# Will this change to a Trainium2 kernel pass its check?

The kernel runs 4 model parts in a row (deberta, vae, musicgen, opt350) on the 8 cores of one Trainium2 chip. It is written with Tile and Bass and kept as a source tree under src/, which a build step joins into one file. The check builds it, runs it in the instruction-level simulator with the race detector on, and compares the outputs with a reference. The source before the change passes.

## The change

~~~diff
--- a/src/common/norm.py
+++ b/src/common/norm.py
@@ -15,13 +15,15 @@
     nc.vector.tensor_scalar(out=out, in0=square, scalar1=1.0 / channels, scalar2=eps, op0=ALU.mult, op1=ALU.add)
     kit.tables.use_ln(nc.scalar.activation(out=out, in_=out, func=ACT.Ln))
     nc.scalar.activation(out=out, in_=out, func=ACT.Exp, scale=-0.5)
-def layer_norm(kit, v, vb, eps, rstd_name, banks):
+def layer_norm(kit, v, vb, eps, rstd_name, banks, work=None):
     nc = kit.nc
     _, kt, n = v.shape
     total = means(kit, vb, banks[0])
     center(kit, v, v, total, slice(0, kt), kt * P)
     nc.scalar.activation(out=vb, in_=v, func=ACT.Square)
     square, rstd = means(kit, vb, banks[1]), kit.new(rstd_name, [n], F32)
+    if work is not None:
+        work(kit)
     inverse_root(kit, rstd[:], square[:], eps, kt * P)
     nc.vector.tensor_tensor(out=v, in0=v, in1=over_tiles(rstd[:], kt), op=ALU.mult)
 def affine(kit, outs, z, params, gain, bias):
--- a/src/deberta/finish.py
+++ b/src/deberta/finish.py
@@ -2,10 +2,10 @@
 from src.common.norm import affine, layer_norm
 from src.common.pe import turn
 from src.deberta import config as c
-def run(kit):
+def run(kit, work):
     nc, par = kit.nc, kit.d_params
     v, vb = kit.kept["d_sum"], kit.kept["d_sumb"]
-    layer_norm(kit, v[:], vb[:], c.EPS, "d_rstd", (0, 1))
+    layer_norm(kit, v[:], vb[:], c.EPS, "d_rstd", (0, 1), work)
     y0T = kit.sb("y0T", [c.KT, c.OWN])
     affine(kit, [y0T], v, par, "g_m", "b_m")
 def by_rows(kit):
--- a/src/musicgen/attend.py
+++ b/src/musicgen/attend.py
@@ -60,21 +60,22 @@
         for m in range(4):
             at = (half + m) * P
             last = chain(nc, acc[:, m, :], [(kit.kept[w][:, r, at : at + P], every[:, r, :]) for r in range(8)])
-            if at == 0:
+            if at == 0 and w == "m_wco":
                 kit.stream.hold(last)
         nc.vector.tensor_tensor(out=x[:, tiles, :], in0=acc[:], in1=x[:, tiles, :], op=ALU.add)
         nc.scalar.copy(xb[:, tiles, :], x[:, tiles, :])
     return x, xb
-def self_attention(kit, *meanwhile):
+def self_attention(kit, work, *meanwhile):
     nc, odd, x, bias = kit.nc, kit.kept["y1odd"], kit.sb("m_x", [c.KT, P], F32), kit.kept["m_bias"]
     cb, sq, rstd = centered(kit, odd, odd)
     qT, kT, v, column = kit.sb("m_qT", [P]), kit.sb("m_kT", [P]), kit.sb("m_v", [P]), kit.sb("m_rcol", [1], F32)
-    q, k = product(kit, "m_wq", cb, 0), product(kit, "m_wk", cb, 1)
+    q, k = product(kit, "m_wq", cb, 5), product(kit, "m_wk", cb, 6)
     spread_root(kit, sq, rstd)
     acc = kit.arena.bank(2, [P + 1], F32, "v")
     chain(nc, acc[:, P : P + 1], [(sq[:, i, :], kit.consts.ones[:, 0:1]) for i in range(4)])
     inverse_root(kit, column[:], acc[:, P : P + 1], c.EPS, 4 * P)
     chain(nc, acc[:, :P], [(cb[:, i % 4, :], kit.kept["m_wv"][:, i, :]) for i in range(c.KT)])
+    work(kit)
     finished(kit, qT, q, rstd, bias[:, 0:1], 0.125)
     finished(kit, kT, k, rstd, bias[:, 1:2], 1.0)
     nc.scalar.activation(out=v[:], in_=acc[:, :P], func=ACT.Copy, scale=column[:])
--- a/src/musicgen/loads.py
+++ b/src/musicgen/loads.py
@@ -15,14 +15,15 @@
         matrix(kit, f"m_w{n}", f"musicgen_w_{n}", c.MT, 128)
     for n in ("q", "k", "v", "cq"):
         matrix(kit, f"m_w{n}", f"musicgen_w_{n}", c.KT, 128)
-    matrix(kit, "m_wo", "musicgen_w_o", c.KT, c.D)
+    matrix(kit, "m_wup", "musicgen_w_up", c.KT, c.HID)
     mask = kit.sb("m_mask", [P], F32)
     kit.nc.gpsimd.memset(mask[:], 0.0)
     kit.nc.gpsimd.affine_select(out=mask[:], in_=mask[:], pattern=[[-1, P]], compare_op=ALU.is_ge, fill=c.MASKED, base=0, channel_multiplier=1)
 def second(kit):
+    matrix(kit, "m_wo", "musicgen_w_o", c.KT, c.D)
+def third(kit):
     matrix(kit, "m_wco", "musicgen_w_co", c.KT, c.D)
-def third(kit):
-    matrix(kit, "m_wup", "musicgen_w_up", c.KT, c.HID)
+def fourth(kit):
     matrix(kit, "m_wdn", "musicgen_w_down", 32, 128)
 def source(kit):
     nc = kit.nc
@@ -37,10 +38,10 @@
     chain(nc, acc[:, 1, :], [(memT[:, k, :], kit.kept["m_wcv"][:, k, :]) for k in range(c.MT)])
     nc.vector.tensor_copy(keys[:], acc[:, 0, :])
     nc.vector.tensor_copy(values[:], acc[:, 1, :])
-def fold(kit):
-    nc, par, bank = kit.nc, kit.m_params, kit.arena.bank
+def biases(kit):
+    nc, par = kit.nc, kit.m_params
     b, bias = kit.sb("m_b16", [3, c.KT]), kit.sb("m_bias", [8], F32)
-    acc = bank(4, [8], F32, "bias")
+    acc = kit.arena.bank(7, [8], F32, "bias")
     for i, n in enumerate(("b_a", "b_c", "b_m")):
         nc.vector.tensor_copy(b[:, i, :], par.cols_of(n))
     for col, (w, at, norm) in enumerate((("q", 0, 0), ("k", 0, 0), ("v", 0, 0), ("cq", 0, 1), *(("up", m * P, 2) for m in range(4)))):
@@ -48,8 +49,9 @@
     nc.vector.tensor_copy(bias[:], acc[:])
     for col in (0, 3):
         nc.vector.tensor_scalar(out=bias[:, col : col + 1], in0=bias[:, col : col + 1], scalar1=0.125, scalar2=None, op0=ALU.mult)
+def gains(kit):
     for w, gain in (("q", "g_a"), ("k", "g_a"), ("v", "g_a"), ("cq", "g_c"), ("up", "g_m")):
         for k in range(c.KT):
             tile = kit.kept[f"m_w{w}"][:, k, :]
-            nc.vector.tensor_scalar(out=tile, in0=tile, scalar1=par.col(gain, k), scalar2=None, op0=ALU.mult)
+            kit.nc.gpsimd.tensor_scalar(out=tile, in0=tile, scalar1=kit.m_params.col(gain, k), scalar2=None, op0=ALU.mult)
 
--- a/src/musicgen/plan.py
+++ b/src/musicgen/plan.py
@@ -6,19 +6,19 @@
     span("m_cols", 4 * 48, "d_tokens", "v_attend"),
     span("m_mask", 512, "d_feed", "m_self"),
     *(span(f"m_w{n}", HEADS, "d_feed", "m_self") for n in "qkv"),
-    span("m_wo", c.KT * ALL, "d_feed", "m_cross"),
+    span("m_wo", c.KT * ALL, "v_conv1", "m_cross"),
     span("m_wcq", HEADS, "d_feed", "m_cross"),
-    span("m_wck", 2 * c.MT * 128, "d_feed", "v_conv2"),
-    span("m_wcv", 2 * c.MT * 128, "d_feed", "v_conv2"),
-    span("m_mem", 2 * c.MEM, "d_feed", "v_conv2"),
-    span("m_memT", 2 * c.MEM, "v_conv2", "v_conv2"),
-    span("m_ckT", 256, "v_conv2", "m_cross"),
-    span("m_cv", 256, "v_conv2", "m_cross"),
-    span("m_wco", c.KT * ALL, "v_conv1", "m_feed"),
-    span("m_wup", 2 * c.KT * c.HID, "v_conv2", "m_feed"),
-    span("m_wdn", 2 * 32 * 128, "v_conv2", "o_merge"),
-    span("m_b16", 64, "v_conv1", "v_attend"),
-    span("m_bias", 32, "v_conv1", "m_feed"),
+    span("m_wck", 2 * c.MT * 128, "d_feed", "m_self"),
+    span("m_wcv", 2 * c.MT * 128, "d_feed", "m_self"),
+    span("m_mem", 2 * c.MEM, "d_feed", "m_self"),
+    span("m_memT", 2 * c.MEM, "m_self", "m_self"),
+    span("m_ckT", 256, "m_self", "m_cross"),
+    span("m_cv", 256, "m_self", "m_cross"),
+    span("m_wco", c.KT * ALL, "v_conv2", "m_feed"),
+    span("m_wup", 2 * c.KT * c.HID, "d_feed", "m_feed"),
+    span("m_wdn", 2 * 32 * 128, "v_attend", "o_merge"),
+    span("m_b16", 64, "d_finish", "v_conv1"),
+    span("m_bias", 32, "d_finish", "m_feed"),
     span("m_x", 2 * ALL, "m_self", "o_merge"),
     span("m_xb", ALL, "m_cross", "m_feed"),
     span("m_c", ALL, "m_self", "m_feed"),
--- a/src/schedule.py
+++ b/src/schedule.py
@@ -38,24 +38,28 @@
     for params in (kit.v_params, kit.m_params, kit.o_params):
         params.turn(7)
 def by_hand(kit):
-    d_finish.run(kit)
-    v_conv.first(kit, v_fold.turn_query_key)
+    d_finish.run(kit, m_loads.biases)
+    v_conv.first(kit, v_fold.wait_1, v_fold.normed_1, v_fold.conv_1)
     m_loads.second(kit)
-    v_conv.second(kit, v_fold.query_key, m_loads.source)
+    v_conv.second(kit, v_fold.wait_2, v_fold.normed_2, v_fold.conv_2)
     m_loads.third(kit)
-    v_mix.run(kit, d_finish.by_rows, v_fold.value_out, m_loads.fold)
+    v_mix.run(kit, v_fold.wait_3, d_finish.by_rows)
     d_finish.send(kit)
     o_loads.first(kit)
+    m_loads.fourth(kit)
     v_attend.run(kit)
-    mixes = m_attend.self_attention(kit, v_finish.run, o_loads.zero_blocks)
+    mixes = m_attend.self_attention(kit, own_output, m_loads.source, o_loads.zero_blocks)
+    mixes = m_attend.cross_attention(kit, mixes, first_cache)
     o_loads.second(kit)
-    mixes = m_attend.cross_attention(kit, mixes, first_cache)
     m_feed.run(kit, mixes, second_cache)
     m_finish.hand_over(kit)
     o_attend.run(kit)
     o_merge.run(kit, m_feed.rest, m_finish.output)
     o_feed.run(kit)
     o_finish.run(kit)
+def own_output(kit):
+    v_attend.own(kit)
+    v_finish.run(kit)
 def first_cache(kit):
     o_loads.turn_cache(kit, 0, 12)
 def second_cache(kit):
@@ -74,6 +78,7 @@
         ):
             step(kit)
         engine = mybir.EngineType
+        m_loads.gains(kit)
         with tc.manual_schedule(engines={engine.PE, engine.DVE, engine.Activation}):
             by_hand(kit)
 
--- a/src/vae/attend.py
+++ b/src/vae/attend.py
@@ -37,7 +37,7 @@
     kit.nc.scalar.copy(pT[:, 4:8, TILES[t]], acc[:, 4:8, :])
 def run(kit):
     nc, bank, vec = kit.nc, kit.arena.bank, kit.kept["v_vec"]
-    hq, x2 = kit.kept["v_hq"], kit.kept["v_x2"]
+    hq = kit.kept["v_hq"]
     qk, row, line = kit.sb("v_qk", [c.CT, Q]), kit.sb("v_row", [Q]), bank(0, [Q], F32, "row")
     chain(nc, line[:1, :], [(kit.kept["v_u"][:, k : k + 1], hq[:, k, :]) for k in range(c.CT)])
     nc.vector.tensor_scalar(out=row[:1, :], in0=line[:1, :], scalar1=vec[:1, 3, 0:1], scalar2=None, op0=ALU.add)
@@ -67,9 +67,13 @@
             at = (2 * half + m) * P
             chain(nc, acc[:, m, :], [(kit.kept["v_hr"][:, t, at : at + P], pT[:, t, :]) for t in range(8)])
         (nc.scalar.copy if half else nc.vector.tensor_copy)(ph[:, 2 * half : 2 * half + 2, :], acc[:])
-    odd, y1T, xb = kit.sb("y1odd", [c.CT, P]), kit.sb("y1T", [c.CT, P]), kit.kept["v_x2all"][:].rearrange("p k r i -> p k (r i)")
     accs = through(kit, kit.kept["v_wvo"], ph, (0, 1))
-    for out, res, cols in ((odd, xb[:, :, c.ODD], TILES[0]), (y1T, x2, TILES[1])):
-        for k in range(c.CT):
-            nc.vector.scalar_tensor_tensor(out=out[:, k, :], in0=accs[k // 2][:, k % 2, cols], scalar=vec[:, 2, k : k + 1], in1=res[:, k, :], op0=ALU.add, op1=ALU.add)
+    residual(kit, kit.sb("y1odd", [c.CT, P]), accs, kit.kept["v_x2all"][:].rearrange("p k r i -> p k (r i)")[:, :, c.ODD], TILES[0])
+    kit.kept["v_accs"] = accs
+def own(kit):
+    residual(kit, kit.sb("y1T", [c.CT, P]), kit.kept["v_accs"], kit.kept["v_x2"], TILES[1])
+def residual(kit, out, accs, res, cols):
+    for k in range(c.CT):
+        kit.nc.vector.scalar_tensor_tensor(out=out[:, k, :], in0=accs[k // 2][:, k % 2, cols], scalar=kit.kept["v_vec"][:, 2, k : k + 1],
+                                           in1=res[:, k, :], op0=ALU.add, op1=ALU.add)
 
--- a/src/vae/conv.py
+++ b/src/vae/conv.py
@@ -1,14 +1,14 @@
 from src.common.kit import ACT, ALU, F32, P
 from src.vae import config as c
 from src.vae.group import scale_shift, silu_wide, statistics
-def spread(kit, x, meanwhile):
+def spread(kit, x, work):
     pay, every = statistics(kit, x), kit.sb("v_all", [8, c.CT, 2], F32)
     kit.exchange.gather(every[: c.GROUPS], pay[: c.GROUPS], "R p c i -> S p R c i")
-    for work in meanwhile:
-        work(kit)
+    work(kit)
     return every
-def convolve(kit, x, w, n, scale, shift, edge):
+def convolve(kit, x, w, n, scale, shift, edge, work):
     accs = [kit.arena.bank(1 + m, [n], F32, "conv") for m in range(c.CT)]
+    work(kit)
     for k in range(c.CT):
         h = silu_wide(kit, x, k, scale, shift, edge)
         for m in range(c.CT):
@@ -16,22 +16,24 @@
                 kit.nc.tensor.matmul(accs[m][:], lhsT=w[:, j, k, m * P : m * P + P], rhs=h[:, j : j + n],
                                      start=k == j == 0, stop=k == c.CT - 1 and j == c.TAPS - 1)
     return accs
-def first(kit, *meanwhile):
+def first(kit, wait, normed, conv):
     nc, par, x = kit.nc, kit.v_params, kit.kept["y0T"][:, 0 : c.CT, :]
     bias = kit.sb("v_b1", [c.CT], F32)
     nc.vector.tensor_tensor(out=bias[:], in0=par.cols_of("b_c1c"), in1=par.cols_of("time"), op=ALU.add)
-    every = spread(kit, x[:, :, c.FIRST], meanwhile)
-    accs = convolve(kit, x[:, :, c.WIDE], kit.kept["v_w1"], 130, *scale_shift(kit, every, "g_r1", "b_r1"), 2)
+    every = spread(kit, x[:, :, c.FIRST], wait)
+    accs = convolve(kit, x[:, :, c.WIDE], kit.kept["v_w1"], 130, *scale_shift(kit, every, "g_r1", "b_r1"), 2, normed)
+    conv(kit)
     y = kit.sb("v_y", [c.CT, 130], F32)
     for m in range(c.CT):
         if m % 2:
             nc.scalar.activation(out=y[:, m, :], in_=accs[m][:], func=ACT.Identity, bias=bias[:, m : m + 1])
         else:
             nc.vector.tensor_scalar(out=y[:, m, :], in0=accs[m][:], scalar1=bias[:, m : m + 1], scalar2=None, op0=ALU.add)
-def second(kit, *meanwhile):
+def second(kit, wait, normed, conv):
     nc, par, y = kit.nc, kit.v_params, kit.kept["v_y"]
-    every = spread(kit, y[:, :, 1:129], meanwhile)
-    accs = convolve(kit, y, kit.kept["v_w2"], P, *scale_shift(kit, every, "g_r2", "b_r2"), 1)
+    every = spread(kit, y[:, :, 1:129], wait)
+    accs = convolve(kit, y, kit.kept["v_w2"], P, *scale_shift(kit, every, "g_r2", "b_r2"), 1, normed)
+    conv(kit)
     x, x2, x2b = kit.kept["y0T"], kit.sb("v_x2", [c.CT, P], F32), kit.sb("v_x2b", [c.CT, P])
     for m in range(c.CT):
         nc.vector.scalar_tensor_tensor(out=x2[:, m, :], in0=accs[m][:], scalar=par.col("b_c2c", m), in1=x[:, m, c.FIRST], op0=ALU.add, op1=ALU.add)
--- a/src/vae/fold.py
+++ b/src/vae/fold.py
@@ -1,45 +1,59 @@
 from src.common.kit import ALU, BF16, F32, P
 from src.common.pe import Evac, chain, turn
 from src.vae import config as c
-BANKS = (5, 6)
-def query_key(kit):
-    evac = Evac(kit, "av")
-    product(kit, kit.sb("v_wqk", [c.CT, c.C]), kit.kept["v_wqT"], kit.kept["v_wkT"], evac)
-    vectors(kit, ((kit.kept["v_wkT"], 0, 0), (kit.kept["v_wqT"], 1, 1)))
-    acc, out = kit.arena.bank(BANKS[1], [1], F32, "bb"), kit.kept["v_vec"]
-    b = kit.kept["v_bias"]
-    chain(kit.nc, acc[:1, :], [(b[:, 0, k : k + 1], b[:, 1, k : k + 1]) for k in range(c.CT)])
-    kit.nc.vector.tensor_copy(out[:1, 3, 0:1], acc[:1, :])
-    kit.nc.vector.tensor_copy(kit.sb("v_u", [c.CT])[:], out[:, 1, :])
-def value_out(kit):
-    turned(kit, "v")
-    product(kit, kit.sb("v_wvo", [c.CT, c.C]), kit.kept["v_wvT"], kit.kept["v_wo"], Evac(kit, "av"))
-    vectors(kit, ((kit.kept["v_wo"], 2, 2),))
-    out = kit.kept["v_vec"]
-    kit.nc.vector.tensor_tensor(out=out[:, 2, :], in0=out[:, 2, :], in1=kit.v_params.cols_of("b_o"), op=ALU.add)
-def turn_query_key(kit):
+BANKS = (5, 6, 7, 5)
+PARTS = {"v_wqk": ("v_wqT", "v_wkT"), "v_wvo": ("v_wvT", "v_wo")}
+def biases(kit):
     b = kit.sb("v_bias", [4, c.CT])
     for i, n in enumerate(("b_q", "b_k", "b_v")):
         kit.nc.vector.tensor_copy(b[:, i, :], kit.v_params.cols_of(n))
-    turned(kit, "q")
-    turned(kit, "k")
-def vectors(kit, which):
-    b, out = kit.kept["v_bias"], kit.sb("v_vec", [4, c.CT], F32)
-    for w, col, to in which:
-        acc = kit.arena.bank(BANKS[0], [c.CT], F32, "vec")
-        for m in range(c.CT):
-            chain(kit.nc, acc[:, m : m + 1], [(w[:, k, m * P : m * P + P], b[:, col, k : k + 1]) for k in range(c.CT)])
-        kit.nc.vector.tensor_copy(out[:, to, :], acc[:])
 def turned(kit, n):
     w, wT, evac = kit.kept[f"v_w{n}"], kit.sb(f"v_w{n}T", [c.CT, c.C]), Evac(kit, "av")
     for o in range(c.CT):
-        acc = kit.arena.bank(BANKS[o % 2], [c.CT, P], BF16, "wT")
+        acc = kit.arena.bank(6 + o % 2, [c.CT, P], BF16, "wT")
         for k in range(c.CT):
             turn(kit, acc[:, k, :], w[:, k, o * P : o * P + P])
         evac.copy(wT[:, o, :], acc[:].rearrange("p k c -> p (k c)"))
-def product(kit, out, aT, b, evac):
-    for m in range(c.CT):
-        acc = kit.arena.bank(BANKS[m % 2], [c.C], F32, "ww")
+def start(kit, name, rows):
+    aT, b = (kit.kept[n] for n in PARTS[name])
+    for m in rows:
+        kit.kept[name, m] = acc = kit.arena.bank(BANKS[m], [c.C], F32, "ww")
         chain(kit.nc, acc[:], [(aT[:, k, m * P : m * P + P], b[:, k, :]) for k in range(c.CT)])
-        evac.copy(out[:, m, :], acc[:])
+def end(kit, name, rows):
+    out = kit.sb(name, [c.CT, c.C])
+    for m in rows:
+        (kit.nc.vector.tensor_copy if m % 2 else kit.nc.scalar.copy)(out[:, m, :], kit.kept[name, m][:])
+def vectors(kit):
+    nc, b, out = kit.nc, kit.kept["v_bias"], kit.sb("v_vec", [4, c.CT], F32)
+    acc = kit.arena.bank(6, [4, c.CT], F32, "vec")
+    for i, (w, col) in enumerate((("v_wkT", 0), ("v_wqT", 1), ("v_wo", 2))):
+        for m in range(c.CT):
+            chain(nc, acc[:, i, m : m + 1], [(kit.kept[w][:, k, m * P : m * P + P], b[:, col, k : k + 1]) for k in range(c.CT)])
+    chain(nc, acc[:1, 3, 0:1], [(b[:, 0, k : k + 1], b[:, 1, k : k + 1]) for k in range(c.CT)])
+    nc.vector.tensor_copy(out[:, 0:3, :], acc[:, 0:3, :])
+    nc.vector.tensor_copy(out[:1, 3, 0:1], acc[:1, 3, 0:1])
+    nc.vector.tensor_tensor(out=out[:, 2, :], in0=out[:, 2, :], in1=kit.v_params.cols_of("b_o"), op=ALU.add)
+    nc.vector.tensor_copy(kit.sb("v_u", [c.CT])[:], out[:, 1, :])
+def wait_1(kit):
+    biases(kit)
+    turned(kit, "q")
+    turned(kit, "k")
+def normed_1(kit):
+    start(kit, "v_wqk", (0, 1))
+def conv_1(kit):
+    start(kit, "v_wqk", (2,))
+def wait_2(kit):
+    end(kit, "v_wqk", (0, 1, 2))
+    start(kit, "v_wqk", (3,))
+    turned(kit, "v")
+    end(kit, "v_wqk", (3,))
+def normed_2(kit):
+    start(kit, "v_wvo", (0, 1))
+def conv_2(kit):
+    start(kit, "v_wvo", (2,))
+def wait_3(kit):
+    end(kit, "v_wvo", (0, 1, 2))
+    start(kit, "v_wvo", (3,))
+    vectors(kit)
+    end(kit, "v_wvo", (3,))
 
--- a/src/vae/plan.py
+++ b/src/vae/plan.py
@@ -11,7 +11,7 @@
     span("v_wqk", W, "v_conv1", "v_attend"),
     span("v_wvo", W, "v_conv1", "v_attend"),
     span("v_bias", 32, "v_conv1", "v_conv2"),
-    span("v_vec", 64, "v_conv1", "v_attend"),
+    span("v_vec", 64, "v_conv1", "m_self"),
     span("v_u", 32, "v_conv1", "v_attend"),
     span("v_stat", 4 * 4 * 6, "v_conv1", "v_mix"),
     span("v_mv", 4 * 4 * 2, "v_conv1", "v_mix"),
@@ -22,7 +22,7 @@
     span("v_total", 32, "v_conv1", "v_mix"),
     span("v_h", 2 * 4 * 132, "v_conv1", "v_conv2"),
     span("v_y", 4 * 4 * 130, "v_conv1", "v_conv2"),
-    span("v_x2", 4 * c.C, "v_conv2", "v_attend"),
+    span("v_x2", 4 * c.C, "v_conv2", "m_self"),
     span("v_x2b", 2 * c.C, "v_conv2", "v_mix"),
     span("v_x2all", 8 * 2 * c.C, "d_feed", "v_attend"),
     span("v_hT", 8 * 2 * c.C, "v_mix", "v_attend"),
@@ -36,7 +36,7 @@
     span("v_p1", 2 * c.N, "v_attend", "v_attend"),
     span("v_pT", 4 * c.N, "v_attend", "v_attend"),
     span("v_ph", 4 * c.C, "v_attend", "v_attend"),
-    span("y1T", 2 * c.C, "v_attend", "m_self"),
+    span("y1T", 2 * c.C, "m_self", "m_self"),
     span("y1odd", 2 * c.C, "v_attend", "m_self"),
     span("y1in", 2 * 7 * c.C, "m_self", "m_cross"),
     span("y1rows", 2 * c.C, "m_self", "m_cross"),
~~~

## Review

The diff changes lifetimes in src/musicgen/plan.py and src/vae/plan.py, for example those of m_wo, m_bias and v_vec; v_bias keeps its span. Where are span, the phase names and the arena's bank defined, and which code consumes a tile's first and last phase?

~~~text
$ grep -rnE 'def span|def bank|def sb\(|def new\(|PHASES|phases|def hold|def matrix|def gather|d_finish"|v_bias|"m_self"' src
src/opt350/plan.py:11:    span("o_kT", 2 * c.B * 129, "m_self", "o_attend"),
src/opt350/plan.py:16:    span("o_qb", 2 * c.B * c.PAIRS, "m_self", "o_attend"),
src/deberta/plan.py:4:    span("d_rows", 256, "start", "d_finish"),
src/deberta/plan.py:5:    span("d_cols", 4 * 66, "start", "d_finish"),
src/deberta/plan.py:11:    span("d_own", 2 * c.KT * c.OWN, "d_project", "d_finish"),
src/deberta/plan.py:31:    span("d_sum", 4 * c.KT * c.OWN, "d_merge", "d_finish"),
src/deberta/plan.py:32:    span("d_sumb", 2 * c.KT * c.OWN, "d_merge", "d_finish"),
src/deberta/plan.py:33:    span("d_rstd", 4 * c.OWN, "d_merge", "d_finish"),
src/deberta/plan.py:37:    span("y0T", 2 * c.KT * c.OWN, "d_finish", "v_conv2"),
src/musicgen/plan.py:5:    span("m_rows", 256, "d_tokens", "m_self"),
src/musicgen/plan.py:7:    span("m_mask", 512, "d_feed", "m_self"),
src/musicgen/plan.py:8:    *(span(f"m_w{n}", HEADS, "d_feed", "m_self") for n in "qkv"),
src/musicgen/plan.py:22:    span("m_x", 2 * ALL, "m_self", "o_merge"),
src/musicgen/plan.py:24:    span("m_c", ALL, "m_self", "m_feed"),
src/musicgen/plan.py:25:    span("m_sq", ALL, "m_self", "m_feed"),
src/musicgen/plan.py:26:    span("m_rstd", 512, "m_self", "m_feed"),
src/musicgen/plan.py:27:    span("m_rcol", 32, "m_self", "m_self"),
src/musicgen/plan.py:28:    span("m_qT", 256, "m_self", "m_cross"),
src/musicgen/plan.py:29:    span("m_kT", 256, "m_self", "m_self"),
src/musicgen/plan.py:30:    span("m_v", 256, "m_self", "m_self"),
src/musicgen/plan.py:31:    span("m_s", 1024, "m_self", "m_cross"),
src/musicgen/plan.py:32:    span("m_p", 512, "m_self", "m_cross"),
src/musicgen/plan.py:33:    span("m_pT", 512, "m_self", "m_cross"),
src/musicgen/plan.py:34:    span("m_small", 32, "m_self", "m_cross"),
src/musicgen/plan.py:35:    span("m_mix", 256, "m_self", "m_feed"),
src/musicgen/plan.py:40:    span("m_hidall_l", 64 * 24, "m_self", "m_feed"),
src/musicgen/plan.py:41:    span("m_hidall_r", 64 * 104, "m_self", "o_merge"),
src/musicgen/plan.py:45:    span("o_in", 2 * 8 * 24, "m_self", "o_merge"),
src/musicgen/loads.py:8:def matrix(kit, tile, name, kt, n):
src/vae/plan.py:13:    span("v_bias", 32, "v_conv1", "v_conv2"),
src/vae/plan.py:39:    span("y1T", 2 * c.C, "v_attend", "m_self"),
src/vae/plan.py:40:    span("y1odd", 2 * c.C, "v_attend", "m_self"),
src/vae/plan.py:41:    span("y1in", 2 * 7 * c.C, "m_self", "m_cross"),
src/vae/plan.py:42:    span("y1rows", 2 * c.C, "m_self", "m_cross"),
src/vae/fold.py:10:    b = kit.kept["v_bias"]
src/vae/fold.py:21:    b = kit.sb("v_bias", [4, c.CT])
src/vae/fold.py:27:    b, out = kit.kept["v_bias"], kit.sb("v_vec", [4, c.CT], F32)
src/common/stages.py:2:    "start", "d_tokens", "d_project", "d_attend", "d_merge", "d_feed", "d_finish",
src/common/stages.py:4:    "m_self", "m_cross", "m_feed", "o_attend", "o_merge", "o_feed", "o_finish", "end",
src/common/stages.py:7:def span(name, size, first, last):
(46 lines in all)
~~~

The grep placed matrix in src/musicgen/loads.py line 8 and the stage list in src/common/stages.py; its 40 lines showed neither the arena's bank nor the reader of first and last. The diff splits fold into biases and gains: in src/musicgen/loads.py, do the bias products read the same weight tiles that gains scales in place, and in which order?

~~~text
$ cat -n src/musicgen/loads.py | sed -n '1,56p'
1	from src.common.kit import ALU, BF16, F32, P
2	from src.common.params import Params
3	from src.common.pe import chain, turn
4	from src.musicgen import config as c
5	def params(kit):
6	    rows = [(n, [(0, kit.ins[f"musicgen_{n}"])], 8) for n in ("g_a", "b_a", "g_c", "b_c", "g_m", "b_m")]
7	    kit.m_params = Params(kit, "m", rows, kit.nc.gpsimd)
8	def matrix(kit, tile, name, kt, n):
9	    w = kit.sb(tile, [kt, n])
10	    kit.stream.load(w, (w[:], kit.ins[name].rearrange("(k p) n -> p k n", p=P)))
11	def first(kit):
12	    mem = kit.sb("m_mem", [c.MEM])
13	    kit.stream.load(mem, (mem[:], kit.ins["musicgen_mem"][:, :]))
14	    for n in ("ck", "cv"):
15	        matrix(kit, f"m_w{n}", f"musicgen_w_{n}", c.MT, 128)
16	    for n in ("q", "k", "v", "cq"):
17	        matrix(kit, f"m_w{n}", f"musicgen_w_{n}", c.KT, 128)
18	    matrix(kit, "m_wo", "musicgen_w_o", c.KT, c.D)
19	    mask = kit.sb("m_mask", [P], F32)
20	    kit.nc.gpsimd.memset(mask[:], 0.0)
21	    kit.nc.gpsimd.affine_select(out=mask[:], in_=mask[:], pattern=[[-1, P]], compare_op=ALU.is_ge, fill=c.MASKED, base=0, channel_multiplier=1)
22	def second(kit):
23	    matrix(kit, "m_wco", "musicgen_w_co", c.KT, c.D)
24	def third(kit):
25	    matrix(kit, "m_wup", "musicgen_w_up", c.KT, c.HID)
26	    matrix(kit, "m_wdn", "musicgen_w_down", 32, 128)
27	def source(kit):
28	    nc = kit.nc
29	    mem, memT = kit.kept["m_mem"], kit.sb("m_memT", [c.MT, P])
30	    acc = kit.arena.bank(6, [c.MT, P], BF16, "memT")
31	    for k in range(c.MT):
32	        turn(kit, acc[:, k, :], mem[:, k * P : k * P + P])
33	    nc.scalar.copy(memT[:], acc[:])
34	    keys, values = kit.sb("m_ckT", [P]), kit.sb("m_cv", [P])
35	    acc = kit.arena.bank(7, [2, P], F32, "src")
36	    chain(nc, acc[:, 0, :], [(kit.kept["m_wck"][:, k, :], memT[:, k, :]) for k in range(c.MT)])
37	    chain(nc, acc[:, 1, :], [(memT[:, k, :], kit.kept["m_wcv"][:, k, :]) for k in range(c.MT)])
38	    nc.vector.tensor_copy(keys[:], acc[:, 0, :])
39	    nc.vector.tensor_copy(values[:], acc[:, 1, :])
40	def fold(kit):
41	    nc, par, bank = kit.nc, kit.m_params, kit.arena.bank
42	    b, bias = kit.sb("m_b16", [3, c.KT]), kit.sb("m_bias", [8], F32)
43	    acc = bank(4, [8], F32, "bias")
44	    for i, n in enumerate(("b_a", "b_c", "b_m")):
45	        nc.vector.tensor_copy(b[:, i, :], par.cols_of(n))
46	    for col, (w, at, norm) in enumerate((("q", 0, 0), ("k", 0, 0), ("v", 0, 0), ("cq", 0, 1), *(("up", m * P, 2) for m in range(4)))):
47	        chain(nc, acc[:, col : col + 1], [(kit.kept[f"m_w{w}"][:, k, at : at + P], b[:, norm, k : k + 1]) for k in range(c.KT)])
48	    nc.vector.tensor_copy(bias[:], acc[:])
49	    for col in (0, 3):
50	        nc.vector.tensor_scalar(out=bias[:, col : col + 1], in0=bias[:, col : col + 1], scalar1=0.125, scalar2=None, op0=ALU.mult)
51	    for w, gain in (("q", "g_a"), ("k", "g_a"), ("v", "g_a"), ("cq", "g_c"), ("up", "g_m")):
52	        for k in range(c.KT):
53	            tile = kit.kept[f"m_w{w}"][:, k, :]
54	            nc.vector.tensor_scalar(out=tile, in0=tile, scalar1=par.col(gain, k), scalar2=None, op0=ALU.mult)
~~~

The first grep named the stages in src/common/stages.py, and the diff puts m_loads.gains ahead of the manual_schedule block. In src/schedule.py, which steps stand before that block, and does the emission order put gains before or after the bias products that d_finish.run now calls?

~~~text
$ cat -n src/schedule.py | sed -n '1,80p'
1	from contextlib import ExitStack
2	from concourse import mybir
3	from src.common import consts
4	from src.common.arena import Arena
5	from src.common.exchange import Exchange
6	from src.common.kit import Kit
7	from src.common.stream import Stream
8	from src.common.tables import Tables
9	from src.deberta import attend as d_attend
10	from src.deberta import feed as d_feed
11	from src.deberta import finish as d_finish
12	from src.deberta import loads as d_loads
13	from src.deberta import merge as d_merge
14	from src.deberta import plan as d_plan
15	from src.deberta import project as d_project
16	from src.deberta import tokens as d_tokens
17	from src.musicgen import attend as m_attend
18	from src.musicgen import feed as m_feed
19	from src.musicgen import finish as m_finish
20	from src.musicgen import loads as m_loads
21	from src.musicgen import plan as m_plan
22	from src.opt350 import attend as o_attend
23	from src.opt350 import feed as o_feed
24	from src.opt350 import finish as o_finish
25	from src.opt350 import loads as o_loads
26	from src.opt350 import merge as o_merge
27	from src.opt350 import plan as o_plan
28	from src.vae import attend as v_attend
29	from src.vae import conv as v_conv
30	from src.vae import finish as v_finish
31	from src.vae import fold as v_fold
32	from src.vae import loads as v_loads
33	from src.vae import mix as v_mix
34	from src.vae import plan as v_plan
35	def late_consts(kit):
36	    kit.consts.later(kit)
37	def turn_params(kit):
38	    for params in (kit.v_params, kit.m_params, kit.o_params):
39	        params.turn(7)
40	def by_hand(kit):
41	    d_finish.run(kit)
42	    v_conv.first(kit, v_fold.turn_query_key)
43	    m_loads.second(kit)
44	    v_conv.second(kit, v_fold.query_key, m_loads.source)
45	    m_loads.third(kit)
46	    v_mix.run(kit, d_finish.by_rows, v_fold.value_out, m_loads.fold)
47	    d_finish.send(kit)
48	    o_loads.first(kit)
49	    v_attend.run(kit)
50	    mixes = m_attend.self_attention(kit, v_finish.run, o_loads.zero_blocks)
51	    o_loads.second(kit)
52	    mixes = m_attend.cross_attention(kit, mixes, first_cache)
53	    m_feed.run(kit, mixes, second_cache)
54	    m_finish.hand_over(kit)
55	    o_attend.run(kit)
56	    o_merge.run(kit, m_feed.rest, m_finish.output)
57	    o_feed.run(kit)
58	    o_finish.run(kit)
59	def first_cache(kit):
60	    o_loads.turn_cache(kit, 0, 12)
61	def second_cache(kit):
62	    o_loads.turn_cache(kit, 12, 24)
63	def run(tc, ins, outs):
64	    with ExitStack() as stack:
65	        kit = Kit(tc, ins, outs)
66	        kit.arena = Arena(tc, stack, consts.PLAN + d_plan.PLAN + v_plan.PLAN + m_plan.PLAN + o_plan.PLAN)
67	        kit.stream, kit.exchange = Stream(kit), Exchange(kit)
68	        kit.tables = Tables(kit)
69	        kit.tables.ln_exp()
70	        kit.consts = consts.Consts(kit)
71	        for step in (
72	            d_loads.early, d_tokens.run, d_loads.columns, d_loads.late, late_consts, v_loads.params, m_loads.params, o_loads.params,
73	            d_project.run, d_attend.run, d_merge.run, v_loads.weights, m_loads.first, d_feed.run, turn_params,
74	        ):
75	            step(kit)
76	        engine = mybir.EngineType
77	        with tc.manual_schedule(engines={engine.PE, engine.DVE, engine.Activation}):
78	            by_hand(kit)
~~~

Lines 46 to 54 of src/musicgen/loads.py read m_wq, m_wk, m_wv, m_wcq and m_wup for the biases before scaling them; the diff places gains before by_hand, so that order reverses. Open hazards: that order, shared banks 5 to 7 and 2, memory spans, and the stream. Which src lines take each bank?

~~~text
$ grep -rnE 'bank\(|BANKS|banks|\.hold\(' src
src/opt350/feed.py:8:    acc = kit.arena.bank(1, [4, 32], F32, "up")
src/opt350/feed.py:13:    acc = kit.arena.bank(2, [c.B], F32, "down")
src/opt350/merge.py:19:    acc = kit.arena.bank(0, [8, c.B], F32, "o")
src/opt350/finish.py:9:    y, rows, acc = kit.sb("y3T", [8, c.B]), kit.sb("y3rows", [c.D]), kit.arena.bank(0, [8, P], BF16, "y3")
src/opt350/loads.py:26:        acc = kit.arena.bank(6 + b // 4 % 2, [4, P], BF16, "kT")
src/opt350/attend.py:16:    new = bank(0, [2, 32], F32, "qk")
src/opt350/attend.py:22:    vnew, acc = kit.sb("o_vnew", [P]), bank(1, [P], F32, "vnew")
src/opt350/attend.py:26:    score, small = bank(2, [129], F32, "score"), kit.sb("o_small", [4], F32)
src/opt350/attend.py:34:    turned, pT, diag = bank(3, [c.PAIRS], BF16, "pT"), kit.sb("o_pT", [c.PAIRS]), kit.sb("o_diag", [c.PAIRS])
src/opt350/attend.py:38:    mix, acc = kit.sb("o_mix", [c.B]), bank(1, [c.PAIRS], F32, "mix")
src/deberta/tokens.py:9:        acc = kit.arena.bank(i % 4, [c.KT, P], BF16, "xT")
src/deberta/feed.py:9:        acc = kit.arena.bank(m % 4, [c.OWN], F32, "up")
src/deberta/feed.py:15:        acc = kit.arena.bank(4 + m % 4, [c.OWN], F32, "down")
src/deberta/project.py:12:        acc = bank(4 + i, [512], F32, "k")
src/deberta/project.py:16:        acc = bank((7, 4, 5)[i], [512], F32, "q")
src/deberta/project.py:31:        acc = kit.arena.bank((6, 7, 4)[i // 4], [4, P], F32, "v")
src/deberta/merge.py:12:        acc = kit.arena.bank(m % 4, [c.OWN], F32, "o")
src/deberta/merge.py:15:            kit.stream.hold(last)
src/deberta/finish.py:14:        n, acc = cols.stop - cols.start, kit.arena.bank(5 + i, [c.KT, P], BF16, "y0")
src/deberta/attend.py:16:        score=bank(0, [2 * c.T], F32, "score"), turned=[bank(5, [5, P], BF16, "pT"), bank(6, [5, P], BF16, "pT")], acc=bank(7, [4, P], F32, "mix"),
src/deberta/attend.py:26:        acc = kit.arena.bank(bank, [len(jobs_), P], BF16, "mixT")
src/musicgen/feed.py:20:    acc = kit.arena.bank(bank, [4, n], F32, "up")
src/musicgen/feed.py:36:    acc = kit.arena.bank(bank, [cols.stop - cols.start], F32, "down")
src/musicgen/finish.py:9:    rows, acc = kit.sb("y2rows", [P]), kit.arena.bank(4, [P], BF16, "y2")
src/musicgen/loads.py:30:    acc = kit.arena.bank(6, [c.MT, P], BF16, "memT")
src/musicgen/loads.py:35:    acc = kit.arena.bank(7, [2, P], F32, "src")
src/musicgen/loads.py:43:    acc = bank(4, [8], F32, "bias")
src/musicgen/attend.py:18:    acc, kt = kit.arena.bank(bank, [P], F32, "wc"), cb.shape[1]
src/musicgen/attend.py:28:    score = [bank(b, [P], F32, "score") for b in (1, 2)]
src/musicgen/attend.py:39:    turned, out = bank(0, [2, P], BF16, "pT"), bank(4, [P], F32, "mix")
src/musicgen/attend.py:59:        acc, tiles = kit.arena.bank(1 + half // 4, [4, P], F32, "o"), slice(half, half + 4)
src/musicgen/attend.py:64:                kit.stream.hold(last)
src/musicgen/attend.py:74:    acc = kit.arena.bank(2, [P + 1], F32, "v")
src/vae/mix.py:21:    kit.stream.hold(last)
src/vae/mix.py:25:        acc = kit.arena.bank(6 + t % 2, [c.CT, P], BF16, "hr")
src/vae/conv.py:11:    accs = [kit.arena.bank(1 + m, [n], F32, "conv") for m in range(c.CT)]
src/vae/fold.py:4:BANKS = (5, 6)
src/vae/fold.py:9:    acc, out = kit.arena.bank(BANKS[1], [1], F32, "bb"), kit.kept["v_vec"]
src/vae/fold.py:29:        acc = kit.arena.bank(BANKS[0], [c.CT], F32, "vec")
src/vae/fold.py:36:        acc = kit.arena.bank(BANKS[o % 2], [c.CT, P], BF16, "wT")
(60 lines in all)
~~~

The schedule listing showed m_loads.first and turn_params before the block and d_finish.run as the first step in it, so gains precedes the biases in emission. The schedule also imports Arena from src.common.arena. How does that file turn a span into bytes?

~~~text
$ cat -n src/common/arena.py | sed -n '1,80p'
1	from concourse import mybir
2	from src.common.kit import P
3	SBUF_BYTES = 207 * 1024
4	BANK = 2048
5	ALIGN = 64
6	def place(entries, capacity=SBUF_BYTES):
7	    offsets, done = {}, []
8	    for name, size, first, last in sorted(entries, key=lambda e: (-e[1] * (e[3] - e[2] + 1), e[0])):
9	        size = -(-size // ALIGN) * ALIGN
10	        at = 0
11	        for o, s in sorted((o, s) for o, s, f, l in done if f <= last and first <= l):
12	            if at + size <= o:
13	                break
14	            at = max(at, o + s)
15	        if at + size > capacity:
16	            raise ValueError(f"arena: {name} ({size} bytes, stages {first} to {last}) ends at {at + size}")
17	        offsets[name] = at
18	        done.append((at, size, first, last))
19	    return offsets
20	class Arena:
21	    def __init__(self, tc, stack, entries):
22	        self.sizes = {e[0]: e[1] for e in entries}
23	        assert len(self.sizes) == len(entries), "arena: a name is planned twice"
24	        self.offsets = place(entries)
25	        self.pool = stack.enter_context(tc.sbuf_pool(name="arena", bufs=1))
26	        self.banks = stack.enter_context(tc.psum_pool(name="banks", bufs=1))
27	        self.serial = 0
28	    def sbuf(self, name, shape, dtype):
29	        base = name if name in self.offsets else name.split("#")[0]
30	        self.serial += 1
31	        return self.at(f"{name}_{self.serial}", shape, dtype, self.offsets[base], self.sizes[base])
32	    def ring(self, name, slot, shape, dtype):
33	        size = mybir.dt.size(dtype) * _count(shape)
34	        size = -(-size // 32) * 32
35	        slots = self.sizes[name] // size
36	        self.serial += 1
37	        return self.at(f"{name}_{self.serial}", shape, dtype, self.offsets[name] + slot % slots * size, size)
38	    def at(self, name, shape, dtype, offset, size):
39	        assert mybir.dt.size(dtype) * _count(shape) <= size, (name, shape, size)
40	        return self.pool.tile([P, *shape], dtype, name=name.replace("#", "_"), offset=offset)
41	    def bank(self, bank, shape, dtype, name="acc"):
42	        self.serial += 1
43	        return self.banks.tile([P, *shape], dtype, name=f"{name}_{self.serial}", offset=bank * BANK)
44	def _count(shape):
45	    n = 1
46	    for x in shape:
47	        n *= x
48	    return n
~~~

The loads listing showed matrix calling kit.stream.load, and the diff moves m_wup ahead of m_wo and guards stream.hold with a name test. In src/common/stream.py, which the schedule imports, what does load wait for, what does hold order, and on which queue do the loads stand?

~~~text
$ cat -n src/common/stream.py | sed -n '1,60p'
1	from concourse import mybir
2	from src.common.order import order, wait
3	RING = 24
4	class Stream:
5	    def __init__(self, kit):
6	        self.kit, self.nc, self.tc = kit, kit.nc, kit.tc
7	        self.sems = [kit.tc.alloc_semaphore(f"load{i}") for i in range(RING)]
8	        self.count, self.previous, self.gate = 0, None, None
9	    def hold(self, ins):
10	        self.gate = ins
11	    def load(self, tile, *parts):
12	        sem = self.sems[self.count % RING]
13	        self.count += 1
14	        with self.tc.tile_critical(done={(sem, 16 * len(parts)): [tile[:]]}, name="load") as section:
15	            for dst, src in parts:
16	                self.nc.sync.dma_start(out=dst, in_=src).then_inc(sem, 16)
17	        if self.previous is not None:
18	            order(self.kit, section, self.previous)
19	        if self.gate is not None:
20	            wait(self.kit, section, self.gate.ins)
21	            self.gate = None
22	        self.previous = section
~~~

In src/common/stream.py, load chains to the previous section and consumes one pending gate; src/common/arena.py fixes banks at 2048 bytes each and places spans greedily up to SBUF_BYTES. How a reused bank waits was not shown there. The bank grep lists src/musicgen/attend.py: between the kept v_accs and own, does self_attention take banks 0 or 1?

~~~text
$ cat -n src/musicgen/attend.py | sed -n '1,80p'
1	from src.common.kit import ACT, ALU, AxisX, BF16, F32, P
2	from src.common.norm import center, inverse_root, means
3	from src.common.pe import chain, turn
4	from src.musicgen import config as c
5	HEADS = (slice(0, 64), slice(64, 128))
6	def centered(kit, x, xb):
7	    kt = xb.shape[1]
8	    cb, sq, rstd = kit.new("m_c", [kt, P]), kit.new("m_sq", [kt, P]), kit.new("m_rstd", [P], F32)
9	    total, half = means(kit, xb, 3), kt // 2
10	    for tiles in (slice(0, half), slice(half, kt)):
11	        center(kit, cb, x, total, tiles, kt * P)
12	        kit.nc.scalar.activation(out=sq[:, tiles, :], in_=cb[:, tiles, :], func=ACT.Square)
13	    return cb, sq, rstd
14	def spread_root(kit, sq, rstd):
15	    square = means(kit, sq, 3)
16	    inverse_root(kit, rstd[:], square[:], c.EPS, sq.shape[1] * P)
17	def product(kit, w, cb, bank):
18	    acc, kt = kit.arena.bank(bank, [P], F32, "wc"), cb.shape[1]
19	    chain(kit.nc, acc[:], [(kit.kept[w][:, k, :], cb[:, k % kt, :]) for k in range(c.KT)])
20	    return acc
21	def finished(kit, out, acc, rstd, bias, scale):
22	    kit.nc.vector.scalar_tensor_tensor(out=out[:], in0=acc[:], scalar=scale, in1=rstd[:], op0=ALU.mult, op1=ALU.mult)
23	    kit.nc.vector.tensor_scalar(out=out[:], in0=out[:], scalar1=bias, scalar2=None, op0=ALU.add)
24	def heads(kit, qT, kT, v, mask, bias, *meanwhile):
25	    nc, bank = kit.nc, kit.arena.bank
26	    s, p, pT = kit.new("m_s", [2, P], F32), kit.new("m_p", [2, P]), kit.new("m_pT", [2, P])
27	    small, mix, every = kit.new("m_small", [2, 4], F32), kit.new("m_mix", [P]), kit.new("m_all", [8, P])
28	    score = [bank(b, [P], F32, "score") for b in (1, 2)]
29	    for i, rows in enumerate(HEADS):
30	        nc.tensor.matmul(score[i][:], lhsT=qT[rows, :], rhs=kT[rows, :], start=True, stop=True)
31	    for i in (0, 1):
32	        top = small[:, i, 0:1]
33	        if mask is not None:
34	            nc.vector.tensor_tensor_reduce(out=s[:, i, :], in0=score[i][:], in1=mask[:], scale=-1.0, scalar=3.0e38, op0=ALU.add, op1=ALU.min, accum_out=top)
35	            nc.scalar.activation(out=p[:, i, :], in_=s[:, i, :], func=ACT.Exp, scale=-1.0, bias=top, accum_out=small[:, i, 1:2])
36	        else:
37	            nc.vector.tensor_reduce(out=top, in_=score[i][:], axis=AxisX, op=ALU.max, negate=True)
38	            nc.scalar.activation(out=p[:, i, :], in_=score[i][:], func=ACT.Exp, bias=top, accum_out=small[:, i, 1:2])
39	    turned, out = bank(0, [2, P], BF16, "pT"), bank(4, [P], F32, "mix")
40	    for i in (0, 1):
41	        total = small[:, i, 1:2]
42	        nc.vector.reciprocal(total, total)
43	        nc.vector.tensor_scalar(out=p[:, i, :], in0=p[:, i, :], scalar1=total, scalar2=None, op0=ALU.mult)
44	        turn(kit, turned[:, i, :], p[:, i, :])
45	    nc.vector.tensor_copy(pT[:], turned[:])
46	    for i, rows in enumerate(HEADS):
47	        nc.tensor.matmul(out[rows, :], lhsT=v[:, rows], rhs=pT[:, i, :], start=True, stop=True)
48	    if bias is None:
49	        nc.scalar.copy(mix[:], out[:])
50	    else:
51	        nc.scalar.activation(out=mix[:], in_=out[:], func=ACT.Identity, bias=bias)
52	    kit.exchange.gather(every[:], mix[:], "R p i -> S p R i")
53	    for work in meanwhile:
54	        work(kit)
55	    return every
56	def project(kit, every, w):
57	    nc, x, xb = kit.nc, kit.kept["m_x"], kit.new("m_xb", [c.KT, P])
58	    for half in (0, 4):
59	        acc, tiles = kit.arena.bank(1 + half // 4, [4, P], F32, "o"), slice(half, half + 4)
60	        for m in range(4):
61	            at = (half + m) * P
62	            last = chain(nc, acc[:, m, :], [(kit.kept[w][:, r, at : at + P], every[:, r, :]) for r in range(8)])
63	            if at == 0:
64	                kit.stream.hold(last)
65	        nc.vector.tensor_tensor(out=x[:, tiles, :], in0=acc[:], in1=x[:, tiles, :], op=ALU.add)
66	        nc.scalar.copy(xb[:, tiles, :], x[:, tiles, :])
67	    return x, xb
68	def self_attention(kit, *meanwhile):
69	    nc, odd, x, bias = kit.nc, kit.kept["y1odd"], kit.sb("m_x", [c.KT, P], F32), kit.kept["m_bias"]
70	    cb, sq, rstd = centered(kit, odd, odd)
71	    qT, kT, v, column = kit.sb("m_qT", [P]), kit.sb("m_kT", [P]), kit.sb("m_v", [P]), kit.sb("m_rcol", [1], F32)
72	    q, k = product(kit, "m_wq", cb, 0), product(kit, "m_wk", cb, 1)
73	    spread_root(kit, sq, rstd)
74	    acc = kit.arena.bank(2, [P + 1], F32, "v")
75	    chain(nc, acc[:, P : P + 1], [(sq[:, i, :], kit.consts.ones[:, 0:1]) for i in range(4)])
76	    inverse_root(kit, column[:], acc[:, P : P + 1], c.EPS, 4 * P)
77	    chain(nc, acc[:, :P], [(cb[:, i % 4, :], kit.kept["m_wv"][:, i, :]) for i in range(c.KT)])
78	    finished(kit, qT, q, rstd, bias[:, 0:1], 0.125)
79	    finished(kit, kT, k, rstd, bias[:, 1:2], 1.0)
80	    nc.scalar.activation(out=v[:], in_=acc[:, :P], func=ACT.Copy, scale=column[:])
~~~

Lines 9, 15 and 74 show means on bank 3 and values on 2, and the diff moves q and k (line 72) from banks 0 and 1 to 5 and 6, so self_attention stays off 0 and 1 before its work call. Several bank lines were cut off earlier. In src/vae, which banks do statistics and scale_shift take around the held products?

~~~text
$ grep -rnE 'bank\(|means\(|def |span\("v_(w|b|v|u|x)|through\(|sb\("v_|new\("v_' src/vae
src/vae/mix.py:5:def run(kit, *meanwhile):
src/vae/mix.py:9:    xall = kit.sb("v_x2all", [c.CT, 8, P])
src/vae/mix.py:15:    hT, hq = kit.sb("v_hT", [c.CT, c.N]), kit.sb("v_hq", [c.CT, 2 * P])
src/vae/mix.py:22:def by_rows(kit, tiles):
src/vae/mix.py:23:    hT, hr, evac = kit.kept["v_hT"], kit.sb("v_hr", [8, c.C]), Evac(kit, "va")
src/vae/mix.py:25:        acc = kit.arena.bank(6 + t % 2, [c.CT, P], BF16, "hr")
src/vae/plan.py:7:    span("v_w1", c.TAPS * W, "d_feed", "v_conv1"),
src/vae/plan.py:8:    span("v_w2", c.TAPS * W, "d_feed", "v_conv2"),
src/vae/plan.py:11:    span("v_wqk", W, "v_conv1", "v_attend"),
src/vae/plan.py:12:    span("v_wvo", W, "v_conv1", "v_attend"),
src/vae/plan.py:13:    span("v_bias", 32, "v_conv1", "v_conv2"),
src/vae/plan.py:14:    span("v_vec", 64, "v_conv1", "v_attend"),
src/vae/plan.py:15:    span("v_u", 32, "v_conv1", "v_attend"),
src/vae/plan.py:21:    span("v_b1", 32, "v_conv1", "v_conv1"),
src/vae/plan.py:25:    span("v_x2", 4 * c.C, "v_conv2", "v_attend"),
src/vae/plan.py:26:    span("v_x2b", 2 * c.C, "v_conv2", "v_mix"),
src/vae/plan.py:27:    span("v_x2all", 8 * 2 * c.C, "d_feed", "v_attend"),
src/vae/conv.py:4:def spread(kit, x, meanwhile):
src/vae/conv.py:5:    pay, every = statistics(kit, x), kit.sb("v_all", [8, c.CT, 2], F32)
src/vae/conv.py:10:def convolve(kit, x, w, n, scale, shift, edge):
src/vae/conv.py:11:    accs = [kit.arena.bank(1 + m, [n], F32, "conv") for m in range(c.CT)]
src/vae/conv.py:19:def first(kit, *meanwhile):
src/vae/conv.py:21:    bias = kit.sb("v_b1", [c.CT], F32)
src/vae/conv.py:25:    y = kit.sb("v_y", [c.CT, 130], F32)
src/vae/conv.py:31:def second(kit, *meanwhile):
src/vae/conv.py:35:    x, x2, x2b = kit.kept["y0T"], kit.sb("v_x2", [c.CT, P], F32), kit.sb("v_x2b", [c.CT, P])
src/vae/fold.py:5:def query_key(kit):
src/vae/fold.py:7:    product(kit, kit.sb("v_wqk", [c.CT, c.C]), kit.kept["v_wqT"], kit.kept["v_wkT"], evac)
src/vae/fold.py:9:    acc, out = kit.arena.bank(BANKS[1], [1], F32, "bb"), kit.kept["v_vec"]
src/vae/fold.py:13:    kit.nc.vector.tensor_copy(kit.sb("v_u", [c.CT])[:], out[:, 1, :])
src/vae/fold.py:14:def value_out(kit):
src/vae/fold.py:16:    product(kit, kit.sb("v_wvo", [c.CT, c.C]), kit.kept["v_wvT"], kit.kept["v_wo"], Evac(kit, "av"))
src/vae/fold.py:20:def turn_query_key(kit):
src/vae/fold.py:21:    b = kit.sb("v_bias", [4, c.CT])
src/vae/fold.py:26:def vectors(kit, which):
src/vae/fold.py:27:    b, out = kit.kept["v_bias"], kit.sb("v_vec", [4, c.CT], F32)
src/vae/fold.py:29:        acc = kit.arena.bank(BANKS[0], [c.CT], F32, "vec")
src/vae/fold.py:33:def turned(kit, n):
src/vae/fold.py:36:        acc = kit.arena.bank(BANKS[o % 2], [c.CT, P], BF16, "wT")
src/vae/fold.py:40:def product(kit, out, aT, b, evac):
(69 lines in all)
~~~

The bank list was cut at 40 of 69 lines and did not show group.py's banks, so that hazard stays open. It did show v_bias ending at v_conv2, while the diff's vectors reads it in wait_3 inside v_mix.run. In src/vae/mix.py, which tiles are taken before the work passed to run, and what bears on v_bias there?

~~~text
$ cat -n src/vae/mix.py | sed -n '1,30p'
1	from src.common.kit import ACT, ALU, BF16, F32, P
2	from src.common.pe import Evac, turn
3	from src.vae import config as c
4	from src.vae.group import scale_shift, statistics
5	def run(kit, *meanwhile):
6	    nc = kit.nc
7	    x2, x2b = kit.kept["v_x2"], kit.kept["v_x2b"]
8	    pay, every = statistics(kit, x2[:]), kit.kept["v_all"]
9	    xall = kit.sb("v_x2all", [c.CT, 8, P])
10	    kit.exchange.gather_all([(every[: c.GROUPS], pay[: c.GROUPS], "R p c i -> S p R c i"), (xall[:], x2b[:], "R p c i -> S p c R i")])
11	    for work in meanwhile:
12	        work(kit)
13	    scale, shift = scale_shift(kit, every, "g_at", "b_at", by_ln=True)
14	    flat = xall[:].rearrange("p k r i -> p k (r i)")
15	    hT, hq = kit.sb("v_hT", [c.CT, c.N]), kit.sb("v_hq", [c.CT, 2 * P])
16	    for k in range(c.CT):
17	        s, b = scale[:, k : k + 1], shift[:, k : k + 1]
18	        nc.scalar.activation(out=hq[:, k, :P], in_=flat[:, k, c.ODD], func=ACT.Identity, scale=s, bias=b)
19	        nc.scalar.activation(out=hq[:, k, P:], in_=x2[:, k, :], func=ACT.Identity, scale=s, bias=b)
20	        last = nc.vector.tensor_scalar(out=hT[:, k, :], in0=flat[:, k, :], scalar1=s, scalar2=b, op0=ALU.mult, op1=ALU.add)
21	    kit.stream.hold(last)
22	def by_rows(kit, tiles):
23	    hT, hr, evac = kit.kept["v_hT"], kit.sb("v_hr", [8, c.C]), Evac(kit, "va")
24	    for t in tiles:
25	        acc = kit.arena.bank(6 + t % 2, [c.CT, P], BF16, "hr")
26	        for k in range(c.CT):
27	            turn(kit, acc[:, k, :], hT[:, k, t * P : t * P + P])
28	        evac.copy(hr[:, t, :], acc[:].rearrange("p k c -> p (k c)"))
~~~

Line 9 takes v_x2all, planned from d_feed, before the work call, and v_hT comes after it, so nothing in run overlays v_bias before vectors. statistics and scale_shift come from src/vae/group.py. Which banks do they take while v_wqk or v_wvo products stand in banks 5 to 7 and convolution sums in 1 to 4?

~~~text
$ cat -n src/vae/group.py | sed -n '1,60p'
1	from src.common.consts import rsqrt
2	from src.common.kit import ACT, ALU, AxisX, F32
3	from src.vae import config as c
4	def statistics(kit, x):
5	    nc = kit.nc
6	    st, mv, pay = kit.sb("v_stat", [c.CT, 6], F32), kit.sb("v_mv", [c.CT, 2], F32), kit.sb("v_pay", [c.CT, 2], F32)
7	    for k in range(c.CT):
8	        nc.vector.bn_stats(out=st[:, k, :], in_=x[:, k, :])
9	        nc.vector.bn_aggr(out=mv[:, k, :], in_=st[:, k, :])
10	    sq = kit.sb("v_norm", [8, c.CT], F32)
11	    nc.vector.tensor_tensor(out=sq[:, 0, :], in0=mv[:, :, 0], in1=mv[:, :, 0], op=ALU.mult)
12	    nc.vector.tensor_tensor(out=mv[:, :, 1], in0=sq[:, 0, :], in1=mv[:, :, 1], op=ALU.add)
13	    acc = kit.arena.bank(0, [c.CT, 2], F32, "gsum")
14	    nc.tensor.matmul(acc[: c.GROUPS], lhsT=kit.consts.to_group[:, : c.GROUPS], rhs=mv[:], start=True, stop=True)
15	    nc.vector.tensor_copy(pay[: c.GROUPS], acc[: c.GROUPS])
16	    return pay
17	def scale_shift(kit, every, gain, bias, by_ln=False):
18	    nc, par = kit.nc, kit.v_params
19	    acc, ms = kit.arena.bank(0, [8, 2 * c.CT], F32, "gn"), kit.sb("v_total", [c.CT, 2], F32)
20	    last = nc.tensor.matmul(acc[:], lhsT=kit.consts.from_group[: c.GROUPS, :], rhs=every[: c.GROUPS].rearrange("p r c i -> p r (c i)"), start=True, stop=True)
21	    kit.stream.hold(last)
22	    flat = ms[:].rearrange("p c i -> p (c i)")
23	    nc.vector.tensor_reduce(out=flat, in_=acc[:].rearrange("p r c -> p c r"), axis=AxisX, op=ALU.add)
24	    nc.vector.tensor_scalar(out=flat, in0=flat, scalar1=1.0 / c.SHARE, scalar2=None, op0=ALU.mult)
25	    t = kit.sb("v_norm", [8, c.CT], F32)
26	    sq, var, scale, shift = (t[:, i, :] for i in range(4))
27	    mean = ms[:, :, 0]
28	    nc.vector.tensor_tensor(out=sq, in0=mean, in1=mean, op=ALU.mult)
29	    nc.vector.scalar_tensor_tensor(out=var, in0=ms[:, :, 1], scalar=c.EPS, in1=sq, op0=ALU.add, op1=ALU.subtract)
30	    if by_ln:
31	        kit.tables.use_ln(nc.scalar.activation(out=var, in_=var, func=ACT.Ln))
32	        nc.scalar.activation(out=var, in_=var, func=ACT.Exp, scale=-0.5)
33	    else:
34	        rsqrt(kit, var, var)
35	    nc.vector.tensor_tensor(out=scale, in0=var, in1=par.cols_of(gain), op=ALU.mult)
36	    nc.vector.tensor_tensor(out=sq, in0=mean, in1=scale, op=ALU.mult)
37	    nc.vector.tensor_tensor(out=shift, in0=par.cols_of(bias), in1=sq, op=ALU.subtract)
38	    return scale, shift
39	def silu_wide(kit, x, k, scale, shift, edge):
40	    nc, n = kit.nc, x.shape[-1]
41	    h = kit.sb("v_h", [c.CT, 132])[:, k, :n]
42	    nc.scalar.activation(out=h, in_=x[:, k, :], func=ACT.Silu, scale=scale[:, k : k + 1], bias=shift[:, k : k + 1])
43	    for cols, flag in ((h[:, 0:edge], "low"), (h[:, n - edge : n], "high")):
44	        nc.vector.tensor_scalar(out=cols, in0=cols, scalar1=kit.consts.inner[flag], scalar2=None, op0=ALU.mult)
45	    return h
~~~

Lines 13 and 19 of group.py take bank 0, so statistics and scale_shift touch neither the conv sums nor the held products. The diff moves o_loads.second after cross_attention, whose work first_cache calls turn_cache in src/opt350/loads.py, listed with banks 6 and 7. Does turn_cache read a tile that o_loads.first loads, or one that second loads?

~~~text
$ cat -n src/opt350/loads.py | sed -n '1,50p'
1	from src.common.kit import BF16, P
2	from src.common.params import Params
3	from src.common.pe import Evac, turn
4	from src.musicgen.loads import matrix
5	from src.opt350 import config as c
6	def params(kit):
7	    ins = kit.ins
8	    rows = [(f"b_{n}", [(0, ins[f"opt350_b_{n}"])], 1) for n in "vqk"]
9	    rows += [("b_down", [(0, ins["opt350_b_down"])], 1), ("b_up", [(0, ins["opt350_b_up"])], 4)]
10	    rows += [(n, [(0, ins[f"opt350_{n}"])], 8) for n in ("b_o", "g_a", "b_a", "g_m")] 
11	    rows += [("b_m", [(0, ins["opt350_b_m"])], 8)]
12	    kit.o_params = Params(kit, "o", rows, kit.nc.gpsimd)
13	def first(kit):
14	    for n in "qkv":
15	        matrix(kit, f"o_w{n}", f"opt350_w_{n}", c.KT, 128)
16	    for tile, name in (("o_kraw", "opt350_k_past"), ("o_vpast", "opt350_v_past")):
17	        dst = kit.sb(tile, [c.B, 2, 64])
18	        kit.stream.load(dst, *((dst[:, :, h, :], kit.ins[name][:, h, :, :].rearrange("b s e -> s b e")) for h in (0, 1)))
19	    matrix(kit, "o_wo", "opt350_w_o", c.KT, c.D)
20	def second(kit):
21	    matrix(kit, "o_wup", "opt350_w_up", c.KT, c.HID)
22	    matrix(kit, "o_wdn", "opt350_w_down", 32, 128)
23	def turn_cache(kit, first, end):
24	    raw, kT, evac = kit.kept["o_kraw"], kit.sb("o_kT", [c.B, 129]), Evac(kit, "va")
25	    for b in range(first, end, 4):
26	        acc = kit.arena.bank(6 + b // 4 % 2, [4, P], BF16, "kT")
27	        for j in range(4):
28	            turn(kit, acc[:, j, :], raw[:, b + j, :, :].rearrange("s h e -> s (h e)"))
29	        evac.copy(kT[:, b : b + 4, 0:128], acc[:])
30	def zero_blocks(kit):
31	    kit.nc.gpsimd.memset(kit.sb("o_qb", [c.B, c.PAIRS])[:], 0.0)
~~~

turn_cache reads o_kraw, which lines 16 to 18 load in first, while second takes just o_wup and o_wdn, so moving second breaks no reader here. The decisive order is left: biases after gains would use weights already multiplied by g_a, g_c or g_m. In reference.py, are the musicgen gain and bias trivial values?

~~~text
$ cat -n reference.py | sed -n '1,80p'
1	"""4 layers in a row; each one after the first takes a block of the output before it, and every output is returned.
2	1. One DeBERTa-style relative bias, base layer on 1280 positions.
3	2. SD-VAE-style 1-D residual block and attention on 1024 positions.
4	3. One MusicGen-small decoder layer on 128 positions, attending to 128 source positions.
5	4. One OPT-350M layer, one new token for each of 24 sequences with a cache of 128.
6	"""
7	import jax
8	import jax.numpy as jnp
9	
10	kernel_name = "stack_deberta_vae_musicgen_opt350"
11	
12	
13	def _draw(key, shape, scale, shift):
14	    return (shift + scale * jax.random.normal(key, shape, jnp.float32)).astype(jnp.bfloat16)
15	
16	
17	def setup_inputs():
18	    ks = jax.random.split(jax.random.key(0), 79)
19	    return {
20	        "deberta_x": _draw(ks[0], (1280, 768), 1.0, 0.0),
21	        "deberta_w_q": _draw(ks[1], (768, 768), 0.04691, 0.0),
22	        "deberta_b_q": _draw(ks[2], (768,), 0.1, 0.0),
23	        "deberta_w_k": _draw(ks[3], (768, 768), 0.04691, 0.0),
24	        "deberta_b_k": _draw(ks[4], (768,), 0.1, 0.0),
25	        "deberta_w_v": _draw(ks[5], (768, 768), 0.036084, 0.0),
26	        "deberta_b_v": _draw(ks[6], (768,), 0.1, 0.0),
27	        "deberta_pos_bias": _draw(ks[7], (12, 2559), 1.0, 0.0),
28	        "deberta_w_o": _draw(ks[8], (768, 768), 0.072169, 0.0),
29	        "deberta_b_o": _draw(ks[9], (768,), 0.1, 0.0),
30	        "deberta_g_a": _draw(ks[10], (768,), 0.1, 1.0),
31	        "deberta_b_a": _draw(ks[11], (768,), 0.1, 0.0),
32	        "deberta_w_up": _draw(ks[12], (768, 3072), 0.036084, 0.0),
33	        "deberta_b_up": _draw(ks[13], (3072,), 0.1, 0.0),
34	        "deberta_w_down": _draw(ks[14], (3072, 768), 0.018042, 0.0),
35	        "deberta_b_down": _draw(ks[15], (768,), 0.1, 0.0),
36	        "deberta_g_m": _draw(ks[16], (768,), 0.1, 1.0),
37	        "deberta_b_m": _draw(ks[17], (768,), 0.1, 0.0),
38	        "vae_g_r1": _draw(ks[20], (512,), 0.1, 1.0),
39	        "vae_b_r1": _draw(ks[21], (512,), 0.1, 0.0),
40	        "vae_w_c1": _draw(ks[22], (3, 512, 512), 0.036084, 0.0),
41	        "vae_b_c1c": _draw(ks[23], (512,), 0.1, 0.0),
42	        "vae_time": _draw(ks[24], (1, 512), 0.5, 0.0),
43	        "vae_g_r2": _draw(ks[25], (512,), 0.1, 1.0),
44	        "vae_b_r2": _draw(ks[26], (512,), 0.1, 0.0),
45	        "vae_w_c2": _draw(ks[27], (3, 512, 512), 0.036084, 0.0),
46	        "vae_b_c2c": _draw(ks[28], (512,), 0.1, 0.0),
47	        "vae_g_at": _draw(ks[29], (512,), 0.1, 1.0),
48	        "vae_b_at": _draw(ks[30], (512,), 0.1, 0.0),
49	        "vae_w_q": _draw(ks[31], (512, 512), 0.057452, 0.0),
50	        "vae_b_q": _draw(ks[32], (512,), 0.1, 0.0),
51	        "vae_w_k": _draw(ks[33], (512, 512), 0.057452, 0.0),
52	        "vae_b_k": _draw(ks[34], (512,), 0.1, 0.0),
53	        "vae_w_v": _draw(ks[35], (512, 512), 0.044194, 0.0),
54	        "vae_b_v": _draw(ks[36], (512,), 0.1, 0.0),
55	        "vae_w_o": _draw(ks[37], (512, 512), 0.088388, 0.0),
56	        "vae_b_o": _draw(ks[38], (512,), 0.1, 0.0),
57	        "musicgen_mem": _draw(ks[41], (128, 768), 1.0, 0.0),
58	        "musicgen_g_a": _draw(ks[42], (1024,), 0.1, 1.0),
59	        "musicgen_b_a": _draw(ks[43], (1024,), 0.1, 0.0),
60	        "musicgen_w_q": _draw(ks[44], (1024, 1024), 0.040625, 0.0),
61	        "musicgen_w_k": _draw(ks[45], (1024, 1024), 0.040625, 0.0),
62	        "musicgen_w_v": _draw(ks[46], (1024, 1024), 0.03125, 0.0),
63	        "musicgen_w_o": _draw(ks[47], (1024, 1024), 0.0625, 0.0),
64	        "musicgen_g_c": _draw(ks[48], (1024,), 0.1, 1.0),
65	        "musicgen_b_c": _draw(ks[49], (1024,), 0.1, 0.0),
66	        "musicgen_w_cq": _draw(ks[50], (1024, 1024), 0.040625, 0.0),
67	        "musicgen_w_ck": _draw(ks[51], (768, 1024), 0.04691, 0.0),
68	        "musicgen_w_cv": _draw(ks[52], (768, 1024), 0.036084, 0.0),
69	        "musicgen_w_co": _draw(ks[53], (1024, 1024), 0.0625, 0.0),
70	        "musicgen_g_m": _draw(ks[54], (1024,), 0.1, 1.0),
71	        "musicgen_b_m": _draw(ks[55], (1024,), 0.1, 0.0),
72	        "musicgen_w_up": _draw(ks[56], (1024, 4096), 0.03125, 0.0),
73	        "musicgen_w_down": _draw(ks[57], (4096, 1024), 0.015625, 0.0),
74	        "opt350_w_q": _draw(ks[60], (1024, 1024), 0.040625, 0.0),
75	        "opt350_b_q": _draw(ks[61], (1024,), 0.1, 0.0),
76	        "opt350_w_k": _draw(ks[62], (1024, 1024), 0.040625, 0.0),
77	        "opt350_b_k": _draw(ks[63], (1024,), 0.1, 0.0),
78	        "opt350_w_v": _draw(ks[64], (1024, 1024), 0.03125, 0.0),
79	        "opt350_b_v": _draw(ks[65], (1024,), 0.1, 0.0),
80	        "opt350_k_past": _draw(ks[66], (24, 16, 128, 64), 1.3, 0.0),
~~~

Lines 58 to 72 of reference.py draw the musicgen gains around 1.0 and the biases around 0.0, both with scale 0.1, so neither is trivial; those lines did not show the norm's formula or a tolerance. src/musicgen/attend.py lines 22 and 23 add m_bias unscaled by the norm, as the folded form needs. Does the comparison with the reference reject biases built from gained weights?

## Verdict

1. Alteration: fold splits into biases and gains; products, loads, banks and lifetimes move. 2. Before: src/musicgen/loads.py lines 46 to 48 form m_bias from raw weights, and lines 51 to 54 scale the same m_wq, m_wk, m_wv, m_wcq and m_wup afterwards. 3. Now: gains is emitted ahead of the manual_schedule block, biases inside it through d_finish.run. A wait by emission order would likely put the products after the scaling, so m_bias becomes the bias times gain times weight, the gain counted wrongly. 4. reference.py lines 58 to 71 draw gains near 1.0 and biases near 0.0 with scale 0.1, so the error is real; the tolerance was not read. This weighs most and likely gives wrong values. 5. Banks: group.py lines 13 and 19 take bank 0, conv.py line 11 takes 1 to 4, and the held products 5 to 7. In src/musicgen/attend.py lines 9, 15 and 74 take 3 and 2, and q and k move to 5 and 6. Apart from the (0, 1) that the diff shows for v_wvo, the banks of through and of own_output's finish were not read: open. 6. v_bias: mix.py takes v_x2all, planned from d_feed, before the work passed to it, and v_hT and v_hq after it. 7. src/opt350/loads.py lines 20 to 24: turn_cache reads o_kraw, loaded by first, so moving second breaks no reader. 8. Greedy placement in src/common/arena.py was not recomputed, and reuse waits in the library were not read: open, weighed lower.

Forecast: wrong values.

## The check

~~~text
tile_stack_deberta_vae_musicgen_opt350.py: 46 modules, 1609 lines
Relative error of output 0 in the simulator: 2.747e-03
Relative error of output 1 in the simulator: 3.805e-03
Relative error of output 2 in the simulator: 1.098e-02
Relative error of output 3 in the simulator: 2.172e-02
E   AssertionError: relative error 2.172133e-02 > 2e-2 in output 3
E   assert 0.021721333295454243 < 0.02
1 failed
~~~

## Finding the cause

The run reports 2.172e-02 against the limit 2e-2 in output 3, with 1.098e-02 in output 2, so the values are off without a stall or race report. The cure likely emits gains after d_finish.run. Which other work in src/ goes to the gpsimd engine or its queue, where the scaling would then stand?

~~~text
$ grep -rnE 'gpsimd|manual_schedule|gains|biases' src
src/opt350/loads.py:12:    kit.o_params = Params(kit, "o", rows, kit.nc.gpsimd)
src/opt350/loads.py:31:    kit.nc.gpsimd.memset(kit.sb("o_qb", [c.B, c.PAIRS])[:], 0.0)
src/opt350/attend.py:13:    nc.gpsimd.memset(dup[:], 0.0)
src/deberta/tokens.py:17:        kit.nc.gpsimd.memset(tile, 0.0)
src/musicgen/loads.py:7:    kit.m_params = Params(kit, "m", rows, kit.nc.gpsimd)
src/musicgen/loads.py:20:    kit.nc.gpsimd.memset(mask[:], 0.0)
src/musicgen/loads.py:21:    kit.nc.gpsimd.affine_select(out=mask[:], in_=mask[:], pattern=[[-1, P]], compare_op=ALU.is_ge, fill=c.MASKED, base=0, channel_multiplier=1)
src/musicgen/loads.py:41:def biases(kit):
src/musicgen/loads.py:52:def gains(kit):
src/musicgen/loads.py:56:            kit.nc.gpsimd.tensor_scalar(out=tile, in0=tile, scalar1=kit.m_params.col(gain, k), scalar2=None, op0=ALU.mult)
src/vae/fold.py:6:def biases(kit):
src/vae/fold.py:38:    biases(kit)
src/vae/loads.py:10:    kit.v_params = Params(kit, "v", rows, kit.nc.gpsimd)
src/schedule.py:41:    d_finish.run(kit, m_loads.biases)
src/schedule.py:81:        m_loads.gains(kit)
src/schedule.py:82:        with tc.manual_schedule(engines={engine.PE, engine.DVE, engine.Activation}):
src/common/kit.py:12:        self.engines, self.held = {"sp": nc.sync, "pool": nc.gpsimd, "dve": nc.vector}, {}
src/common/consts.py:28:        nc.gpsimd.memset(self.ones[:], 1.0)
src/common/consts.py:31:        nc.gpsimd.dma_start(out=self.place[:], in_=table[ds(kit.pid.load("pool"), 1), :, :].rearrange("c p k -> (c p) k"))
src/common/consts.py:36:        nc.gpsimd.memset(self.neghalf[:], -0.5)
src/common/consts.py:37:        nc.gpsimd.memset(self.to_group[:], 1.0)
src/common/consts.py:40:        nc.gpsimd.memset(self.from_group[:], 1.0)
src/common/consts.py:44:        nc.gpsimd.affine_select(out=out[:], in_=src, pattern=pattern, compare_op=compare, fill=0.0, base=base, channel_multiplier=per_row)
src/common/consts.py:49:    kit.nc.gpsimd.tensor_tensor(out=out, in0=var, in1=kit.consts.neghalf[: out.shape[0], :n], op=ALU.pow)
src/common/pipeline.py:2:PE, DVE, ACTE, POOL = "tensor", "vector", "scalar", "gpsimd"
~~~

The list shows gpsimd work issued from inside the block too, in src/opt350/loads.py line 31 and src/common/consts.py line 49; schedule.py line 81 emits gains before biases at line 41 runs. What does lib/concourse/tile.py say of manual_schedule: which engines keep the written order, and how are the others placed?

~~~text
$ grep -rnE manual_schedule lib/concourse/tile.py
(nothing)
~~~

lib/concourse/tile.py has no match for manual_schedule, so the question of order is unanswered. Does a page in docs state how listed and unlisted engines are ordered in the block?

~~~text
$ grep -rnE 'manual_schedule|manual schedule' docs
(library or docs, not printed)
~~~

The search pointed to the part on manual schedules in docs/trainium-docs/programming-models/02-tile.md: inside the region, under the default scheduler, an engine named in engines= issues its instructions as written, the scheduler picks the order on engines not named and how the engines interleave, and Tile adds the waits for the data; correctness is not to rest on the order. Line 82 of src/schedule.py does not name gpsimd. Does moving gains behind d_finish.run bring output 3 back under the 2e-2 limit?

The assertion names output 3, whose relative error 2.172e-02 exceeds 2e-2. src/schedule.py line 81, added by the change, calls m_loads.gains before the manual block, and d_finish.run at line 41 calls m_loads.biases inside it. gains scales m_wq, m_wk, m_wv, m_wcq and m_wup in place (src/musicgen/loads.py line 56); biases then forms the products of b_a, b_c and b_m with those tiles. With the scaling emitted first, m_bias receives bias times gain times weight, although finished in src/musicgen/attend.py adds it after the normalisation and needs bias times raw weight. The old fold formed the biases first. The error starts in the third layer and likely grows through the fourth. Emitting gains right after d_finish.run restores the order and leaves the scaling on gpsimd.

~~~diff
--- a/src/schedule.py
+++ b/src/schedule.py
@@ -39,6 +39,7 @@
         params.turn(7)
 def by_hand(kit):
     d_finish.run(kit, m_loads.biases)
+    m_loads.gains(kit)
     v_conv.first(kit, v_fold.wait_1, v_fold.normed_1, v_fold.conv_1)
     m_loads.second(kit)
     v_conv.second(kit, v_fold.wait_2, v_fold.normed_2, v_fold.conv_2)
@@ -78,7 +79,6 @@
         ):
             step(kit)
         engine = mybir.EngineType
-        m_loads.gains(kit)
         with tc.manual_schedule(engines={engine.PE, engine.DVE, engine.Activation}):
             by_hand(kit)
 
~~~

The check should pass. Outputs 0 and 1 should keep 2.747e-03 and 3.805e-03, since neither reads the musicgen weights. Outputs 2 and 3 should fall below their present 1.098e-02 and 2.172e-02, both likely well under the 2e-2 limit, and neither a race nor a stall should be reported.

~~~text
tile_stack_deberta_vae_musicgen_opt350.py: 46 modules, 1609 lines
Relative error of output 0 in the simulator: 2.747e-03
Relative error of output 1 in the simulator: 3.805e-03
Relative error of output 2 in the simulator: 5.024e-03
Relative error of output 3 in the simulator: 9.510e-03
1 passed
~~~

The fix was run again with one part left out at a time (lines of the changed kernel):
- src/schedule.py:42: needed; without it: E   AssertionError: relative error 8.466621e-02 > 2e-2 in output 2
- src/schedule.py:81: needed; without it: E   AssertionError: relative error 9.225750e-02 > 2e-2 in output 2

## Why

In the failing version, src/schedule.py emitted m_loads.gains before the manual block, while d_finish.run, inside the block, led to m_loads.biases. In src/musicgen/loads.py, gains scales m_wq, m_wk, m_wv, m_wcq and m_wup in place, and biases multiplies those tiles by b_a, b_c and b_m. m_bias therefore took in the gain as well, and output 3 failed at 2.172e-02 against 2e-2. Moving only the gains call to just after d_finish.run passed: output 3 fell to 9.510e-03 and output 2 from 1.098e-02 to 5.024e-03, with outputs 0 and 1 unchanged. The runs do not isolate the share of each weight.

In these versions, the check failed where the bias products were emitted after an in-place scaling of their weights, and passed where they were emitted before the one scaling.

Read before the verdict: src/musicgen/loads.py:1-56, src/schedule.py:1-80, src/common/arena.py:1-80, src/common/stream.py:1-60, src/musicgen/attend.py:1-80, src/vae/mix.py:1-30, src/vae/group.py:1-60, src/opt350/loads.py:1-50, reference.py:1-80.
